# Will this change to a Trainium2 kernel pass its check?

The kernel runs 3 model parts in a row (internlm, longf, tinymoe) on the 8 cores of one Trainium2 chip. It is written with Tile and Bass and kept as a source tree under src/, which a build step joins into one file. The check builds it, runs it in the instruction-level simulator with the race detector on, and compares the outputs with a reference. The source before the change passes.

## The change

~~~diff
--- a/src/internlm/gather.py
+++ b/src/internlm/gather.py
@@ -1,4 +1,4 @@
-from src.common.exchange import send
+from src.common.exchange import send, signal
 from src.common.routes import IDS, order, rank, to_any
 from src.internlm.config import FIRST, GROUP, OWN, tile_of
 def pool(k, i):
@@ -13,6 +13,18 @@
                     send(g, to_any(arm, peer), to[:, 0:FIRST], t.mine[:, 0, lo : lo + FIRST], s.x1r0, s.x1s)
                 elif i == tile_of(peer):
                     send(g, to_any(arm, peer), to[:, FIRST:OWN], t.mine[:, i, 128 * h : 128 * h + 128], s.x1r1, s.x1s)
+def tell(k, name):
+    g, s = k.nc.gpsimd, k.s
+    for arm in g.switch_core_id(n=IDS):
+        signal(g, arm, 0, getattr(s, f"{name}{rank(arm)}"), s.sts)
+def hear_sp(k, names):
+    sp, s = k.nc.sync, k.s
+    for arm in sp.switch_core_id(n=IDS):
+        if rank(arm) == 0:
+            for name in names:
+                for r in range(8):
+                    sp.wait_ge(getattr(s, f"{name}{r}"), 1)
+                    sp.drain()
 def sent_pool(k):
     k.nc.gpsimd.wait_ge(k.s.x1s, 8 * GROUP * (8 + 2 * 4))
 
--- a/src/internlm/plan.py
+++ b/src/internlm/plan.py
@@ -15,8 +15,8 @@
     "wo": (B, (128, 16, 1024), BF), "mixT": (B + 32768, (128, 8, 2, 160), BF),
 }
 LOCAL = "idl con sq tx xe acc rp ra ve kt ke sc mx ex rc nm pt te pv me oo ys nt nv zy".split()
-REMOTE = ["x1r0", "x1r1", "y0c", "y0r"]
-SENT = ["x1s", "y0cs", "y0s"]
+REMOTE = ["x1r0", "x1r1", "y0c", "y0r"] + [f"{n}{r}" for n in ("pa", "pb", "pc") for r in range(8)]
+SENT = ["x1s", "y0cs", "y0s", "sts"]
 def load(k):
     nc, t, ins = k.nc, k.t, k.ins
     x = [(t.x[:, i], ins["internlm_x"][128 * i : 128 * i + 128, :]) for i in range(TILES)]
--- a/src/schedule.py
+++ b/src/schedule.py
@@ -176,6 +176,8 @@
     handover.sent_pool(k)
     handover.halo_pool(k)
     deliver.pool(k)
+    k.nc.gpsimd.wait_ge(k.s.me, 16)
+    gather.tell(k, "pa")
     scatter.pool(k)
 def longf_sp(k):
     lplan.load_up(k)
@@ -218,7 +220,9 @@
     scatter.pool(k)
 def mlp_sp(k):
     lplan.load_down(k)
+    gather.hear_sp(k, ("pa", "pb"))
     mplan.load_pieces(k, 2, 5)
+    gather.hear_sp(k, ("pc",))
 def mlp_pe(k):
     gates.pe(k)
     output.begin_pe(k, 1)
@@ -270,10 +274,15 @@
     enter.scale_dve(k)
     enter.gain_dve(k)
 def mlp_pool(k):
+    k.nc.gpsimd.wait_ge(k.s.xv, 1)
+    gather.tell(k, "pb")
     mlp.share_pool(k)
+    k.nc.gpsimd.wait_ge(k.s.dc, 1)
+    gather.tell(k, "pc")
     parts.pool(k, 0)
     parts.pool(k, 1)
     enter.pool(k)
+    k.nc.gpsimd.wait_ge(k.s.sts, 3)
 def experts_sp(k):
     mplan.load_pieces(k, 5, 15)
 def experts_pe(k):
~~~

## Review

The diff adds gather.tell on the Pool engine queue and gather.hear_sp on the sync queue, with semaphores pa, pb, pc, sts. Around the hunk at line 176 of src/schedule.py, what stands before and after the new waits, and what do the pool and sp functions there hold?

~~~text
$ cat -n src/schedule.py | sed -n '150,229p'
150	        if u + 4 in UNITS:
151	            lattend.scores_pe(k, u + 4)
152	    lattend.mix_pe(k, 15)
153	def longf_act(k):
154	    for n in range(2):
155	        lproject.act(k, n)
156	    lattend.exp_act(k, 10)
157	    lattend.exp_act(k, 11)
158	    for u in UNITS:
159	        if u + 2 in UNITS:
160	            lattend.exp_act(k, u + 2)
161	        lattend.turned_act(k, u)
162	def longf_dve(k):
163	    lproject.bias_dve(k)
164	    for n in range(2):
165	        lproject.dve(k, n)
166	    lattend.max_dve(k, 10)
167	    lattend.max_dve(k, 11)
168	    for u in UNITS:
169	        lattend.weigh_dve(k, u)
170	        if u + 2 in UNITS:
171	            lattend.max_dve(k, u + 2)
172	        if u > 10:
173	            lattend.mixed_dve(k, u - 1)
174	    lattend.mixed_dve(k, 15)
175	def longf_pool(k):
176	    handover.sent_pool(k)
177	    handover.halo_pool(k)
178	    deliver.pool(k)
179	    scatter.pool(k)
180	def longf_sp(k):
181	    lplan.load_up(k)
182	    mplan.load_pieces(k, 1, 2)
183	def longf_pe(k):
184	    warm.pe(k, 14, 6)
185	    for n in range(2):
186	        lproject.pe(k, n)
187	    for u in (10, 11, 12):
188	        lattend.scores_pe(k, u)
189	    lattend.turn_pe(k, 10)
190	    lattend.turn_pe(k, 11)
191	    lattend.mix_pe(k, 10)
192	    lattend.scores_pe(k, 13)
193	    lattend.turn_pe(k, 12)
194	    lattend.mix_pe(k, 11)
195	    lattend.scores_pe(k, 14)
196	    lattend.scores_pe(k, 15)
197	    lattend.mix_pe(k, 12)
198	    lattend.turn_pe(k, 13)
199	    for u in (14, 15):
200	        lattend.turn_pe(k, u)
201	        lattend.mix_pe(k, u - 1)
202	    lattend.mix_pe(k, 15)
203	def longf_act(k):
204	    for n in range(2):
205	        lproject.act(k, n)
206	    for step, u in zip("xxtxttxxtxtt", (10, 11, 10, 12, 11, 12, 13, 14, 13, 15, 14, 15)):
207	        (lattend.exp_act if step == "x" else lattend.turned_act)(k, u)
208	def longf_dve(k):
209	    lproject.bias_dve(k)
210	    for n in range(2):
211	        lproject.dve(k, n)
212	    steps = {"m": lattend.max_dve, "w": lattend.weigh_dve, "o": lattend.mixed_dve}
213	    for step, u in zip("mmwmwowommwomwowoo", (10, 11, 10, 12, 11, 10, 12, 11, 13, 14, 13, 12, 15, 14, 13, 15, 14, 15)):
214	        steps[step](k, u)
215	def longf_pool(k):
216	    handover.sent_pool(k)
217	    handover.halo_pool(k)
218	    scatter.pool(k)
219	def mlp_sp(k):
220	    lplan.load_down(k)
221	    mplan.load_pieces(k, 2, 5)
222	def mlp_pe(k):
223	    gates.pe(k)
224	    output.begin_pe(k, 1)
225	    for b in (3, 4, 5):
226	        output.block_pe(k, 1, b)
227	    loutput.pe(k)
228	    output.begin_pe(k, 2)
229	    output.block_pe(k, 2, 6)
~~~

Lines 175 and 215 show two definitions named longf_pool in one file; the hunk's pa signal goes into the first, and in Python a later definition replaces an earlier one. The lines did not show which one runs or which waits on me exist. Which lines of src/ use longf_pool, the phase names, or globals to pick these functions, and is the first one stored before line 215?

~~~text
$ grep -rnE 'longf|mlp_pool|mlp_sp|globals\(|getattr\(|PHASES|_pool\(k\):' src
src/tinymoe/gates.py:3:from src.longf.config import FIRST_UNIT, UNITS
src/tinymoe/down.py:14:            last = pe.matmul(y, t.hid3[:, e % 2, f], getattr(t, f"piece{j}")[:, f, 512 * b : 512 * b + 512], start=e == 0 and f == 0, stop=False, skip_group_check=True)
src/tinymoe/experts.py:17:    w, acc = getattr(t, f"piece{j}"), rows(k, kind, e)
src/tinymoe/reduce.py:4:from src.longf.config import HEADS
src/tinymoe/reduce.py:6:def clear_pool(k):
src/tinymoe/reduce.py:19:def scatter_pool(k):
src/tinymoe/reduce.py:34:def finish_pool(k):
src/tinymoe/config.py:2:from src.longf.config import LOADS as BEFORE
src/tinymoe/plan.py:38:        dst, src = getattr(k.t, f"piece{j}"), k.ins["tinymoe_w_" + kind][e]
src/main.py:5:from src.longf import plan as longf
src/main.py:12:        **{f"longf_{n}": (None, FOUR) for n in ("w_q", "w_k", "w_v", "w_up")}, "longf_w_down": (FOUR, None),
src/main.py:13:        **{f"longf_{n}": (FOUR,) for n in ("b_q", "b_k", "b_v", "b_up")},
src/main.py:27:def tile_stack_internlm_longf_tinymoe_kernel(tc, ins, outs):
src/main.py:31:    k.t = arena.place(nc, {**consts.PLACES, **internlm.PLACES, **longf.PLACES, **tinymoe.PLACES})
src/main.py:33:    sems = {n: tc.alloc_semaphore(n, fresh=True) for n in internlm.REMOTE + longf.REMOTE + tinymoe.REMOTE}
src/main.py:34:    sems |= {n: tc.alloc_semaphore(n) for n in internlm.LOCAL + longf.LOCAL + tinymoe.LOCAL + internlm.SENT + longf.SENT + tinymoe.SENT}
src/main.py:38:    section(k, "longf", k.s.go2, {}, schedule.LONGF)
src/NAME:1:stack_internlm_longf_tinymoe
src/schedule.py:3:from src.longf import attend as lattend
src/schedule.py:4:from src.longf import finish, handover, mlp, parts, scatter
src/schedule.py:5:from src.longf import output as loutput
src/schedule.py:6:from src.longf import plan as lplan
src/schedule.py:7:from src.longf import project as lproject
src/schedule.py:126:def attention_pool(k):
src/schedule.py:140:def longf_pe(k):
src/schedule.py:153:def longf_act(k):
src/schedule.py:162:def longf_dve(k):
src/schedule.py:175:def longf_pool(k):
src/schedule.py:180:def longf_sp(k):
src/schedule.py:183:def longf_pe(k):
src/schedule.py:203:def longf_act(k):
src/schedule.py:208:def longf_dve(k):
src/schedule.py:215:def longf_pool(k):
src/schedule.py:219:def mlp_sp(k):
src/schedule.py:272:def mlp_pool(k):
src/schedule.py:297:def experts_pool(k):
src/schedule.py:306:LONGF = (longf_sp, longf_pool, longf_pe, longf_act, longf_dve)
src/schedule.py:308:MLP = (mlp_sp, mlp_pool, mlp_pe, mlp_act, mlp_dve)
src/internlm/project.py:17:            last = pe.matmul(acc[:, a:b], t.hT[:, i % 2, c], getattr(t, w)[:, c], start=c == 0 and n == 0, stop=c == CHUNKS - 1, skip_group_check=True)
src/internlm/deliver.py:8:def credit_pool(k):
(84 lines in all)
~~~

The grep showed line 306 building LONGF after line 215, so the second longf_pool, without the pa signal, is likely the one used. It did not show the waits on me or a store of the first. What do lines 255 to 310 put ahead of pb and pc on Pool, and what do lines 300 to 310 bind?

~~~text
$ cat -n src/schedule.py | sed -n '255,314p'
255	    deliver.act(k)
256	    finish.act(k)
257	    enter.squares_act(k)
258	    enter.rms_act(k)
259	def mlp_dve(k):
260	    gates.diagonal_dve(k)
261	    gates.dve(k)
262	    output.dve(k, 1)
263	    loutput.dve(k)
264	    mlp.turned_dve(k)
265	    output.dve(k, 2)
266	    loutput.rest_dve(k)
267	    parts.copy_dve(k)
268	    parts.add_dve(k)
269	    finish.dve(k)
270	    enter.scale_dve(k)
271	    enter.gain_dve(k)
272	def mlp_pool(k):
273	    mlp.share_pool(k)
274	    parts.pool(k, 0)
275	    parts.pool(k, 1)
276	    enter.pool(k)
277	def experts_sp(k):
278	    mplan.load_pieces(k, 5, 15)
279	def experts_pe(k):
280	    for e in range(5):
281	        experts.pe(k, "gate", e)
282	        experts.pe(k, "up", e)
283	        if e:
284	            down.pe(k, e - 1)
285	    down.pe(k, 4)
286	def experts_act(k):
287	    k.nc.scalar.preload_act_table_set("silu_and_others")
288	    for e in range(5):
289	        experts.silu_act(k, e)
290	    reduce.copy_act(k, 1)
291	def experts_dve(k):
292	    for e in range(5):
293	        experts.hidden_dve(k, e)
294	    reduce.copy_dve(k, 0)
295	    reduce.copy_dve(k, 2)
296	    reduce.add_dve(k)
297	def experts_pool(k):
298	    deliver.pool(k)
299	    finish.clear_pool(k)
300	    finish.pool(k)
301	    reduce.clear_pool(k)
302	    finish.arrived_pool(k)
303	    reduce.scatter_pool(k)
304	    reduce.finish_pool(k)
305	ATTENTION = (consts.act, attention_sp, attention_pool, attention_pe, attention_act, attention_dve)
306	LONGF = (longf_sp, longf_pool, longf_pe, longf_act, longf_dve)
307	ARRIVAL = (deliver.arrived_sp,)
308	MLP = (mlp_sp, mlp_pool, mlp_pe, mlp_act, mlp_dve)
309	EXPERTS = (experts_sp, experts_pool, experts_pe, experts_act, experts_dve)
~~~

The earlier grep showed LONGF bound at line 306 of src/schedule.py, but src/build.py joins the tree into one file and was not read. If the join renames or keeps the first of two equal names, the pa signal would run. Which lines of src/build.py handle def, names and duplicates?

~~~text
$ grep -rnE . src/build.py
1:"""Joins the modules under src/ into the graded kernel file: python src/build.py [output file].
3:The modules import each other as usual, by full path: "from src.common.arena import place", "from src.common import arena".
4:The walk starts at src/main.py. In the joined file each module's top-level names get the module's path as a prefix, so two
5:modules may use the same name. Not supported: "import *", imports of src modules inside a function, look-ups of a
6:module's names by string (globals(), getattr on a module), assignments to another module's names.
7:"""
8:import ast
9:import json
10:import sys
11:from pathlib import Path
13:SRC = Path(__file__).resolve().parent
14:NAME = (SRC / "NAME").read_text().strip()
15:FUNCS = (ast.FunctionDef, ast.AsyncFunctionDef, ast.Lambda)
16:COMPS = (ast.ListComp, ast.SetComp, ast.DictComp, ast.GeneratorExp)
19:def path_of(module):
20:    return SRC.parent / (module.replace(".", "/") + ".py")
23:def bound(nodes):
24:    """Names that these statements bind in their own scope."""
25:    out, todo = set(), list(nodes)
26:    while todo:
27:        n = todo.pop()
28:        if isinstance(n, (ast.FunctionDef, ast.AsyncFunctionDef, ast.ClassDef)):
29:            out.add(n.name)
30:        elif isinstance(n, (ast.Import, ast.ImportFrom)):
31:            out |= {(a.asname or a.name).split(".")[0] for a in n.names}
32:        elif isinstance(n, COMPS):
33:            todo += [x for x in ast.walk(n) if isinstance(x, ast.NamedExpr)]
34:        elif not isinstance(n, ast.Lambda):
35:            if isinstance(n, ast.Name) and not isinstance(n.ctx, ast.Load):
36:                out.add(n.id)
37:            if isinstance(n, (ast.ExceptHandler, ast.MatchAs, ast.MatchStar)) and n.name:
38:                out.add(n.name)
39:            todo += ast.iter_child_nodes(n)
40:    return out
43:class Module:
44:    def __init__(self, name):
45:        self.name, self.text = name, path_of(name).read_text()
46:        self.tree = ast.parse(self.text, str(path_of(name)))
47:        self.prefix = "" if name == "src.main" else name.removeprefix("src.").replace(".", "_") + "__"
48:        self.names, self.modules, self.drop, self.edits, self.strong, self.futures = {}, {}, [], [], set(), []
(182 lines in all)
~~~

Lines 305 to 309 bind the phases after both definitions, and src/build.py's header says that each module's top-level names get a prefix, so that two modules may use the same name; its handling of duplicates within one module is not yet shown. What do send and signal in src/common/exchange.py add to sts and to the target, and can two calls of tell reach the count of 3?

~~~text
$ grep -rnE . src/common/exchange.py
1:from src.common.routes import for_signal
2:def send(g, to, out, in_, recv, sent):
3:    pid, rid, mask = to
4:    g.remote_dma(out, in_, recv, sent, pid, rid, mask)
5:def signal(g, arm, peer, recv, sent):
6:    pid, rid, mask = for_signal(arm, peer)
7:    g.remote_sem_update(recv, sent, pid, rid, mask)
~~~

The src/build.py lines read so far show a prefix per module, with bound() returning a set, but not what happens to two equal def names. Do lines 48 to 127 rename, drop or reorder a repeated top-level function, so that the first longf_pool could still run?

~~~text
$ cat -n src/build.py | sed -n '48,127p'
48	        self.names, self.modules, self.drop, self.edits, self.strong, self.futures = {}, {}, [], [], set(), []
49	        for n in ast.walk(self.tree):
50	            ours = isinstance(n, ast.ImportFrom) and (n.level or (n.module or "").split(".")[0] == "src")
51	            ours = ours or isinstance(n, ast.Import) and any(a.name.split(".")[0] == "src" for a in n.names)
52	            if ours and (n not in self.tree.body or getattr(n, "level", 0)):
53	                sys.exit(f"{path_of(name)}:{n.lineno}: import src modules at the top of the file, by full path")
54	            if ours:
55	                self.drop.append(n)
56	                for a in n.names:
57	                    if isinstance(n, ast.Import):
58	                        if not a.asname:
59	                            sys.exit(f"{path_of(name)}:{n.lineno}: write 'import {a.name} as x'")
60	                        self.modules[a.asname] = a.name
61	                    elif path_of(f"{n.module}.{a.name}").exists():
62	                        self.modules[a.asname or a.name] = f"{n.module}.{a.name}"
63	                    else:
64	                        self.names[a.asname or a.name] = (n.module, a.name, n.lineno)
65	            elif isinstance(n, ast.ImportFrom) and n.module == "__future__":
66	                self.drop.append(n)
67	        self.own = bound(n for n in self.tree.body if n not in self.drop)
68	        self.imports = list(dict.fromkeys([m for m, _, _ in self.names.values()] + list(self.modules.values())))
69	
70	    def resolve(self, name, at):
71	        if name in self.own:
72	            return self.name, self.prefix + name
73	        if name not in self.names:
74	            sys.exit(f"{at}: {self.name} has no name {name}")
75	        module, there, line = self.names[name]
76	        return load(module).resolve(there, f"{path_of(self.name)}:{line}")
77	
78	    def edit(self, line, col, old, new):
79	        if new != old:
80	            self.edits.append((line, col, old, new))
81	
82	    def visit(self, n, scopes, top):
83	        """scopes: the local names of the enclosing functions; top: whether n runs when the module is loaded."""
84	        local = lambda name: any(name in s for s in scopes)
85	        at = f"{path_of(self.name)}:{getattr(n, 'lineno', 0)}"
86	        if isinstance(n, ast.Attribute) and isinstance(n.value, ast.Name) and n.value.id in self.modules and not local(n.value.id):
87	            assert isinstance(n.ctx, ast.Load) and n.lineno == n.end_lineno, f"{at}: not supported"
88	            home, new = load(self.modules[n.value.id]).resolve(n.attr, at)
89	            self.edits.append((n.lineno, n.col_offset, n.end_col_offset, new))
90	            top and self.strong.add(home)
91	            return
92	        if isinstance(n, ast.Name):
93	            if not local(n.id) and (n.id in self.own or n.id in self.names):
94	                home, new = self.resolve(n.id, at)
95	                self.edit(n.lineno, n.col_offset, n.id, new)
96	                top and self.strong.add(home)
97	            return
98	        if isinstance(n, (ast.Import, ast.ImportFrom)):
99	            if not scopes and self.prefix:
100	                for a in n.names:
101	                    short = (a.asname or a.name).split(".")[0]
102	                    if a.asname or "." not in a.name:
103	                        self.edits.append((a.lineno, a.col_offset, a.end_col_offset, f"{a.name} as {self.prefix}{short}"))
104	                    else:
105	                        self.edits.append((a.lineno, a.col_offset, a.end_col_offset, f"{a.name}, {short} as {self.prefix}{short}"))
106	            return
107	        if isinstance(n, ast.Global):
108	            self.edits.append((n.lineno, n.col_offset, n.end_col_offset, "global " + ", ".join(self.prefix + x for x in n.names)))
109	            return
110	        if isinstance(n, (ast.FunctionDef, ast.AsyncFunctionDef, ast.ClassDef)) and not local(n.name) and n.name in self.own:
111	            line = self.text.split("\n")[n.lineno - 1].encode()
112	            self.edit(n.lineno, line.index(n.name.encode(), line.index(b"class " if isinstance(n, ast.ClassDef) else b"def ", n.col_offset) + 4), n.name, self.prefix + n.name)
113	        if isinstance(n, FUNCS):
114	            a = n.args
115	            args = [*a.posonlyargs, *a.args, *a.kwonlyargs, *filter(None, (a.vararg, a.kwarg))]
116	            outer = [*a.defaults, *filter(None, a.kw_defaults), *getattr(n, "decorator_list", ())]
117	            outer += [x for x in (*(y.annotation for y in args), getattr(n, "returns", None)) if x]
118	            for x in outer:
119	                self.visit(x, scopes, top)
120	            body = n.body if isinstance(n.body, list) else [n.body]
121	            mine = bound(body) | {x.arg for x in args}
122	            mine -= {g for x in ast.walk(n) if isinstance(x, ast.Global) for g in x.names}
123	            inner = [s for s in scopes if not isinstance(s, frozenset)] + [mine]
124	            for x in body:
125	                self.visit(x, inner, False)
126	        elif isinstance(n, ast.ClassDef):
127	            for x in (*n.bases, *n.keywords, *n.decorator_list):
~~~

The plan.py hunk adds pa, pb and pc for r in range(8), which is 24 names, plus sts. Whether the chip has room is open. Which lines of src/ allocate, name or clear the semaphores, and where are me, xv, dc and sts set or waited on?

~~~text
$ grep -rnE 'LOCAL|REMOTE|SENT|s\.(me|xv|dc|sts)\b|semaphore|gather' src
src/tinymoe/gates.py:17:    pe.wait_ge(s.me, FIRST_UNIT + UNITS)
src/tinymoe/down.py:11:            pe.wait_ge(s.dc, 1)
src/tinymoe/layer.py:24:    recv, sent = tc.alloc_semaphore("x5r", fresh=True), tc.alloc_semaphore("x5s")
src/tinymoe/layer.py:68:    recv, sent = tc.alloc_semaphore("x6r", fresh=True), tc.alloc_semaphore("x6s")
src/tinymoe/layer.py:75:    recv, sent = tc.alloc_semaphore("y2r", fresh=True), tc.alloc_semaphore("y2s")
src/tinymoe/plan.py:15:LOCAL = "gp gq rq xs hp hw mg mu sl sb hd dw yy pd pa su zy2".split()
src/tinymoe/plan.py:16:REMOTE = ["x5r", "x6r", "x7r"]
src/tinymoe/plan.py:17:SENT = ["x5s", "x6s", "x7s"]
src/main.py:30:    k.ring, k.big = stream.semaphores(tc)
src/main.py:33:    sems = {n: tc.alloc_semaphore(n, fresh=True) for n in internlm.REMOTE + longf.REMOTE + tinymoe.REMOTE}
src/main.py:34:    sems |= {n: tc.alloc_semaphore(n) for n in internlm.LOCAL + longf.LOCAL + tinymoe.LOCAL + internlm.SENT + longf.SENT + tinymoe.SENT}
src/main.py:35:    sems |= {n: tc.alloc_semaphore(n) for n in ("go1", "go2", "go3", "go4", "y0d", "y1d", "y2d")}
src/schedule.py:2:from src.internlm import attend, deliver, gather, heads, norm, output, plan, project, turn
src/schedule.py:130:    gather.pool(k, 0)
src/schedule.py:132:    gather.pool(k, 1)
src/schedule.py:134:    gather.pool(k, 2)
src/schedule.py:135:    gather.pool(k, 3)
src/schedule.py:136:    gather.pool(k, 4)
src/schedule.py:139:    gather.sent_pool(k)
src/internlm/layer.py:90:    recv, sent = tc.alloc_semaphore("x1r", fresh=True), tc.alloc_semaphore("x1s")
src/internlm/layer.py:108:    recv, sent = tc.alloc_semaphore("y0r", fresh=True), tc.alloc_semaphore("y0s")
src/internlm/plan.py:17:LOCAL = "idl con sq tx xe acc rp ra ve kt ke sc mx ex rc nm pt te pv me oo ys nt nv zy".split()
src/internlm/plan.py:18:REMOTE = ["x1r0", "x1r1", "y0c", "y0r"]
src/internlm/plan.py:19:SENT = ["x1s", "y0cs", "y0s"]
src/internlm/attend.py:32:    softmax.mix_pe(k, u, k.bank[7][:, 0:128], [k.t.v[:, j] for j in range(i + 1)], [(k.s.ve, i + 1), (k.s.me, u)])
src/internlm/gather.py:6:    g.wait_ge(s.me, GROUP * (i + 1))
src/common/stream.py:2:def semaphores(tc):
src/common/stream.py:3:    return [tc.alloc_semaphore(f"ring{n}") for n in range(RING)], [tc.alloc_semaphore(f"big{n}") for n in range(BIG)]
src/common/softmax.py:52:    copy(dst, mix).then_inc(k.s.me, 1)
src/longf/parts.py:8:    k.nc.vector.tensor_copy(k.t.part2[:, 0], output_of(k, 0)).then_inc(k.s.dc, 1)
src/longf/parts.py:14:    g.wait_ge(s.dd if tile else s.dc, 1)
src/longf/handover.py:4:from src.longf.config import LOCAL_TILE
src/longf/handover.py:10:        l = LOCAL_TILE[me // 4][tile_of(me)]
src/longf/config.py:11:LOCAL_TILE = ({1: 0, 2: 1}, {4: 0, 3: 1})
src/longf/config.py:12:LOCAL_TOKEN = (0, 64, 128, 192, 128, 192, 0, 64)
src/longf/layer.py:12:    recv, sent = tc.alloc_semaphore("x2r", fresh=True), tc.alloc_semaphore("x2s")
src/longf/layer.py:96:    recv, sent = tc.alloc_semaphore("x3r", fresh=True), tc.alloc_semaphore("x3s")
src/longf/layer.py:154:    recv, sent = tc.alloc_semaphore("y1r", fresh=True), tc.alloc_semaphore("y1s")
src/longf/mlp.py:16:    k.nc.vector.tensor_copy(k.t.x1T.rearrange("p c h t -> p (c h t)"), k.bank16[4][:, 0:HALF]).then_inc(k.s.xv, 1)
src/longf/mlp.py:19:    g.wait_ge(s.xv, 1)
(48 lines in all)
~~~

src/common/exchange.py lines 5 to 7 pass signal to remote_sem_update without giving an amount, and src/build.py lines 110 to 112 give both definitions the same prefixed name. src/main.py lines 33 to 35 allocate each name. Which lines of lib/concourse set how many semaphores exist and what remote_sem_update adds?

~~~text
$ grep -rnE 'def remote_sem_update|def alloc_semaphore|NUM_SEM|num_sem|MAX_SEM|max_sem|out of semaphores|[Nn]ot enough semaphores|never (be )?(reach|incremented|satisf)|[Uu]nsatisf' lib/concourse
(library or docs, not printed)
~~~

The src/ grep showed that xv is raised in src/longf/mlp.py line 16 and dc in src/longf/parts.py line 8; the effect of a remote semaphore update was not shown there. What do the docs pages say of semaphore numbers and of remote_sem_update amounts?

~~~text
$ grep -rnE 'remote_sem_update|semaphores? (per|in all|available|limit)|[0-9]+ semaphores|[Dd]eadlock' docs
(library or docs, not printed)
~~~

The lib/ and docs greps did not show the amount of a remote update. How many names do the plans and streams already allocate?

~~~text
$ grep -rnE '^ *(LOCAL|REMOTE|SENT|RING|BIG)\b|RING, BIG|BIG, RING|RING =|\bsts\b' src
src/tinymoe/plan.py:15:LOCAL = "gp gq rq xs hp hw mg mu sl sb hd dw yy pd pa su zy2".split()
src/tinymoe/plan.py:16:REMOTE = ["x5r", "x6r", "x7r"]
src/tinymoe/plan.py:17:SENT = ["x5s", "x6s", "x7s"]
src/internlm/plan.py:17:LOCAL = "idl con sq tx xe acc rp ra ve kt ke sc mx ex rc nm pt te pv me oo ys nt nv zy".split()
src/internlm/plan.py:18:REMOTE = ["x1r0", "x1r1", "y0c", "y0r"]
src/internlm/plan.py:19:SENT = ["x1s", "y0cs", "y0s"]
src/common/stream.py:1:RING, BIG, PARTS = 16, 4, 3
src/longf/plan.py:18:LOCAL = "bb lk lq ld la lo st pr rs ct xb xf xt xv up ge dn dc dd zz yb zy1".split()
src/longf/plan.py:19:REMOTE = ["x2r0", "x2r1", "x2o", "x2h", "x3r", "x4r", "x4b", "y1c", "y1r"]
src/longf/plan.py:20:SENT = ["x2s", "x2hs", "x3s", "x4s", "y1cs", "y1s"]
~~~

The lib/ grep did not print a definition of remote_sem_update, and src/common/exchange.py line 7 gives it recv and sent without an amount. Which lines of lib/concourse state what remote_sem_update adds to its recv and sent semaphores?

~~~text
$ grep -rnE 'remote_sem_update|remote_semaphore_update|RemoteSemUpdate' lib/concourse
(library or docs, not printed)
~~~

The lib/ grep pointed to lib/concourse/tile.py line 1217 and lib/concourse/bass.py line 788 but showed no amount for remote_sem_update, so the count on sts stays likely; the plan lines gave the names allocated. The earlier lib/ grep named get_compiler_max_sem_num in lib/concourse/bass_core_rust.py line 84. Which lines tell how many semaphores that leaves a kernel, against 25 more?

~~~text
$ grep -rnE 'get_compiler_max_sem_num|COMPILER_MAX_SEM_NUM|semaphore_range|kernel_sem|free_semaphores|range\([0-9]+, 256\)|of 256|256 sem' lib/concourse
(library or docs, not printed)
~~~

The last lines named a kernel semaphore range in lib/concourse/bass.py line 92 but gave no number, so room for the 25 added names stays open, weighed as unlikely to fail. The pa hazard is decided: src/schedule.py line 306 binds the second longf_pool, and the hunk edits the first. Does the check stop on the wait for pa0?

## Verdict

1. The change adds signals pa, pb and pc from Pool to rank 0, waits for them on the sync engine there in mlp_sp, and a wait on sts for 3 in mlp_pool.
2. The hunk puts tell(k, "pa") into the longf_pool of src/schedule.py line 175, the one with deliver.pool. Line 215 defines longf_pool again, without deliver.pool and without the signal. LONGF at line 306 is bound after both, so it holds the second; src/main.py line 38 runs LONGF. src/build.py lines 110 to 112 give both definitions the same prefixed name, so the join does not likely keep the first.
3. pb and pc are signalled from mlp_pool, defined once in the printed lines and listed in MLP at line 308. The waits ahead of them meet xv (src/longf/mlp.py line 16) and dc (src/longf/parts.py line 8).
4. Nothing guarded this before, as the waits are new. Now hear_sp on rank 0 needs pa0 to be at least 1 before load_pieces(k, 2, 5), and the function that would raise it is not run. The sync queue of rank 0 should stop for ever.
5. On Pool, sts likely gets one increment for pb and one for pc, short of 3, so the wait after enter.pool likely blocks too. The amount of remote_sem_update was not read.
6. Still open: room for 25 more semaphores. The kernel's range was not read; a refusal there is unlikely.
7. The weightiest risk fires: deadlock.

Forecast: deadlock.

## The check

~~~text
tile_stack_internlm_longf_tinymoe.py: 38 modules, 1525 lines
E   concourse.bass_interp.DeadlockException: Deadlock detected!
Core 1 deadlocked waiting for Sem228 (sts), sem=2 is_ge 3 in I-22243
Core 1 deadlocked waiting for Sem227 (y0s), sem=0 is_ge 32 in I-22439:  SP EventSemaphore wait:S[y0s]>=32 wait:S[go2]>=1  layer=timed_kernel
Core 1 deadlocked waiting for Sem243 (y1d), sem=0 is_ge 1 in I-22086: ACT DMACopy wait:S[y1d]>=1 out=[dt.bfloat16@out_1_set:[[768, 64], [49152, 8], [1, 384]]] in=[dt.bfloat16@timed_kernel/y1_165_set:[[3072, 64], [384, 8], [1, 384]]] queue=qActDynamicHW mode=Copy oob_is_err=True cce_op=AluOpType.bypass single_packet=False ant_dge_precooked=False  update:S[DMAHW0_88]+=16 layer=timed_kernel
Core 1 deadlocked waiting for Sem97 (barrier_Pool_Activation_PE_DVE_SP_release), sem=0 is_ge 1 in I-22375:  PE EventSemaphore wait:S[barrier_Pool_Activation_PE_DVE_SP_release]>=1  update:S[barrier_Pool_Activation_PE_DVE_SP_release]--1 layer=timed_kernel
Core 1 deadlocked waiting for Sem159 (x6r), sem=0 is_ge 64 in I-21909: DVE TensorTensor wait:S[x6r]>=64 out=[dt.float32@timed_kernel/s1_171_set:[[768, 96], [1, 768]]] in=[dt.float32@timed_kernel/got_172_set:[[1536, 96], [1, 768]], dt.float32@timed_kernel/got_172_set+768:[[1536, 96], [1, 768]]] op=AluOpType.add  update:S[su]++1 layer=timed_kernel
(cores stuck: [0, 1, 2, 3, 4, 5, 6, 7]; every core's waits and its program are in check.log)
1 failed
~~~

## Finding the cause

The check stopped with Deadlock detected, and core 1 reports sts at 2 with a wait for 3; the printed lines did not show rank 0's wait on pa0. Which waits does check.log list for each core on pa, pb, pc and sts, and at which values?

~~~text
$ grep -rnE '\((p[abc][0-7]|sts)\)|S\[(p[abc][0-7]|sts)\]' check.log
17: Core 1 deadlocked waiting for Sem228 (sts), sem=2 is_ge 3 in instruction I-22243
5708: Core 0 deadlocked waiting for Sem125 (pa0), sem=0 is_ge 1 in instruction I-13562
5709: Core 0 deadlocked waiting for Sem228 (sts), sem=2 is_ge 3 in instruction I-22243
7943: Core 3 deadlocked waiting for Sem228 (sts), sem=2 is_ge 3 in instruction I-22243
10781: Core 6 deadlocked waiting for Sem228 (sts), sem=2 is_ge 3 in instruction I-22243
13357: Core 2 deadlocked waiting for Sem228 (sts), sem=2 is_ge 3 in instruction I-22243
14219: Core 4 deadlocked waiting for Sem228 (sts), sem=2 is_ge 3 in instruction I-22243
14264: Core 5 deadlocked waiting for Sem228 (sts), sem=2 is_ge 3 in instruction I-22243
16595: Core 7 deadlocked waiting for Sem228 (sts), sem=2 is_ge 3 in instruction I-22243
64971: I-13562:  SP Drain wait:S[pa0]>=1 is_reset_sema=False  layer=timed_kernel
64972: I-13564:  SP Drain wait:S[pa1]>=1 is_reset_sema=False  layer=timed_kernel
64973: I-13566:  SP Drain wait:S[pa2]>=1 is_reset_sema=False  layer=timed_kernel
64974: I-13568:  SP Drain wait:S[pa3]>=1 is_reset_sema=False  layer=timed_kernel
64975: I-13570:  SP Drain wait:S[pa4]>=1 is_reset_sema=False  layer=timed_kernel
64976: I-13572:  SP Drain wait:S[pa5]>=1 is_reset_sema=False  layer=timed_kernel
64977: I-13574:  SP Drain wait:S[pa6]>=1 is_reset_sema=False  layer=timed_kernel
64978: I-13576:  SP Drain wait:S[pa7]>=1 is_reset_sema=False  layer=timed_kernel
64979: I-13578:  SP Drain wait:S[pb0]>=1 is_reset_sema=False  layer=timed_kernel
64980: I-13580:  SP Drain wait:S[pb1]>=1 is_reset_sema=False  layer=timed_kernel
64981: I-13582:  SP Drain wait:S[pb2]>=1 is_reset_sema=False  layer=timed_kernel
64982: I-13584:  SP Drain wait:S[pb3]>=1 is_reset_sema=False  layer=timed_kernel
64983: I-13586:  SP Drain wait:S[pb4]>=1 is_reset_sema=False  layer=timed_kernel
64984: I-13588:  SP Drain wait:S[pb5]>=1 is_reset_sema=False  layer=timed_kernel
64985: I-13590:  SP Drain wait:S[pb6]>=1 is_reset_sema=False  layer=timed_kernel
64986: I-13592:  SP Drain wait:S[pb7]>=1 is_reset_sema=False  layer=timed_kernel
64998: I-13600:  SP Drain wait:S[pa0]>=1 is_reset_sema=False  layer=timed_kernel
64999: I-13602:  SP Drain wait:S[pa1]>=1 is_reset_sema=False  layer=timed_kernel
65000: I-13604:  SP Drain wait:S[pa2]>=1 is_reset_sema=False  layer=timed_kernel
65001: I-13606:  SP Drain wait:S[pa3]>=1 is_reset_sema=False  layer=timed_kernel
65002: I-13608:  SP Drain wait:S[pa4]>=1 is_reset_sema=False  layer=timed_kernel
65003: I-13610:  SP Drain wait:S[pa5]>=1 is_reset_sema=False  layer=timed_kernel
65004: I-13612:  SP Drain wait:S[pa6]>=1 is_reset_sema=False  layer=timed_kernel
65005: I-13614:  SP Drain wait:S[pa7]>=1 is_reset_sema=False  layer=timed_kernel
65006: I-13616:  SP Drain wait:S[pb0]>=1 is_reset_sema=False  layer=timed_kernel
65007: I-13618:  SP Drain wait:S[pb1]>=1 is_reset_sema=False  layer=timed_kernel
65008: I-13620:  SP Drain wait:S[pb2]>=1 is_reset_sema=False  layer=timed_kernel
[cut]
~~~

The grep shows that core 0 holds pa0 at 0 against 1 (check.log line 5708), and every core printed there holds sts at 2 against 3. If the pa signal moves into the running longf_pool, a wait on me for 16 precedes scatter.pool. Does scatter.pool, defined in the module imported at src/schedule.py line 4, have waits or sends that the last units need?

~~~text
$ cat -n src/longf/scatter.py | sed -n '1,60p'
1	from src.common.exchange import send
2	from src.common.routes import IDS, order, rank, to_near
3	from src.longf.config import FIRST_UNIT, HEADS, LOCAL_TOKEN, UNITS
4	def pool(k):
5	    g, t, s = k.nc.gpsimd, k.t, k.s
6	    g.wait_ge(s.me, FIRST_UNIT + UNITS)
7	    for arm in g.switch_core_id(n=IDS):
8	        me = rank(arm)
9	        for peer in order(me)[::2]:
10	            lo = LOCAL_TOKEN[peer]
11	            for h in range(HEADS):
12	                head = HEADS * (me % 4) + h
13	                send(g, to_near(arm, peer), t.mixo[64 * (head % 2) : 64 * (head % 2) + 64, head // 2], t.lmix[:, h, lo : lo + 64], s.x3r, s.x3s)
~~~

Line 6 of src/longf/scatter.py shows that scatter.pool itself first waits for me at FIRST_UNIT + UNITS, ahead of its sends. The printed lines gave no values of these two names. Do they add up to the 16 of the hunk, so that the moved wait is the same as that one?

~~~text
$ grep -rnE '\b(FIRST_UNIT|UNITS|GROUP)\b.*=|^UNITS' src
src/internlm/config.py:4:GROUP = 2
src/internlm/config.py:6:UNITS = TILES * GROUP
src/longf/config.py:8:FIRST_UNIT = 10
src/longf/config.py:9:UNITS = 6
~~~

The values are settled: FIRST_UNIT is 10 and UNITS is 6 in src/longf/config.py lines 8 and 9, so src/longf/scatter.py line 6 waits for me at 16, the same count as the hunk. With the signal in the running longf_pool, does the check pass, or does another wait stop it?

The log names core 0 waiting for pa0 at 0 against 1 (check.log line 5708) and sts at 2 against 3 on every core from 0 to 7. The change put gather.tell(k, "pa") into the longf_pool that starts at src/schedule.py line 175. A second def longf_pool, further down and without the signal, replaces it before LONGF is bound, so pa0 to pa7 get no increment. Rank 0's sync engine then stops at the first wait of gather.hear_sp(k, ("pa", "pb")) in mlp_sp. The tells for pb and pc did run and brought sts to 2, so the Pool wait for 3 that the change added after enter.pool stops too. The change edited the definition that is not run.

~~~diff
--- a/src/schedule.py
+++ b/src/schedule.py
@@ -217,6 +217,8 @@
 def longf_pool(k):
     handover.sent_pool(k)
     handover.halo_pool(k)
+    k.nc.gpsimd.wait_ge(k.s.me, 16)
+    gather.tell(k, "pa")
     scatter.pool(k)
 def mlp_sp(k):
     lplan.load_down(k)
~~~

The kernel likely passes. Each core should signal pa once me is 16, the count that scatter.pool waits for in any case; rank 0 should then hear pa0 to pa7, and sts should reach 3 on each core, so both added waits are likely met.

~~~text
tile_stack_internlm_longf_tinymoe.py: 38 modules, 1527 lines
Relative error of output 0 in the simulator: 3.439e-03
Relative error of output 1 in the simulator: 5.692e-03
Relative error of output 2 in the simulator: 6.726e-03
1 passed
~~~

## Why

src/schedule.py defines longf_pool twice, at lines 175 and 215 before the change, and LONGF, bound after both at line 306, holds the second. The change put the pa signal into the first, which was not run. In the failed run the sync engine of core 0 waited for pa0 at 0 against 1, and sts stood at 2 against 3 on all eight cores: the signals for pb and pc had run, the one for pa had not. The patch added the same wait on me for 16 and the same signal to the second longf_pool, ahead of scatter.pool, left the first as it was, and the check passed.

In these runs, the pa signal written only in the earlier longf_pool definition left its waits unmet, and written also in the later one it met them.

Read before the verdict: src/schedule.py:150-229, src/schedule.py:255-314, src/build.py:48-127.
